# Will this change to a Trainium2 kernel pass its check?

The kernel runs 3 model parts in a row (pythia1b, helium, granmoe) on the 8 cores of one Trainium2 chip. It is written with Tile and Bass and kept as a source tree under src/, which a build step joins into one file. The check builds it, runs it in the instruction-level simulator with the race detector on, and compares the outputs with a reference. The source before the change passes.

## The change

~~~diff
--- a/src/common/rows.py
+++ b/src/common/rows.py
@@ -26,6 +26,9 @@
             if len(rows.shape) == 3 and len(out.shape) == 2:
                 out = out.rearrange("(t p) n -> p t n", p=Q)
             queue.dma_start(out=out, in_=rows)
+def both(queue, own, rows, out):
+    n = own.shape[-1]
+    return [(queue, own[:, :, 0], out[:, 0:n]), (queue, rows[:, :, 1:8].rearrange("p t r f -> p t (r f)"), out[:, n:8 * n])]
 def half(queue, tensors, out, j):
     tiles = out.rearrange("(t p) (r j f) -> t p r j f", p=Q, j=2, f=P)
     return [(queue, rows, tiles[t, :, :, j]) for t, rows in enumerate(tensors)]
--- a/src/helium/down.py
+++ b/src/helium/down.py
@@ -1,21 +1,45 @@
 from src.common import matmul
 from src.common.names import ALU, P
 from src.common.order import wait
-from src.helium.config import FF, ROWS
-def tile(k, s, d):
-    nc, p = k.nc, k.he
-    bank = k.banks.next(s)
-    pairs = [(p.w_down[f // 2][0:n, f % 2, d * P:(d + 1) * P], p.hid[f][0:n]) for f, n in enumerate(FF)]
-    done = matmul.group(k, bank, bank.f[:, 0:ROWS], pairs)
-    row, part = k.py.y[d % 2], p.part[d // 8]
-    wait(nc.vector, done)
-    bank.free = k.dve.up(nc.vector.scalar_tensor_tensor(out=part[:, d % 8, :], in0=row[:, d // 2, :], scalar=0.125, in1=bank.f[:, 0:ROWS], op0=ALU.mult, op1=ALU.add))
-    s.frees(bank.free, part, row)
-    return done
+from src.helium.config import FF, LAST, ROWS
+ONE_BY_ONE = 3
+def operands(k, d):
+    p = k.he
+    return [(p.w_down[f // 2][0:n, f % 2, d * P:(d + 1) * P], p.hid[f][0:n]) for f, n in enumerate(FF)]
+def add_residual(k, s, d, src, done, part, out, rows):
+    row = k.py.y[d % 2]
+    wait(k.nc.vector, done)
+    there = k.dve.up(k.nc.vector.scalar_tensor_tensor(out=out, in0=row[:, d // 2, rows], scalar=0.125, in1=src[:, rows], op0=ALU.mult, op1=ALU.add))
+    s.frees(there, part, row)
+    return there
+def finish(k, s, d, bank, src, done):
+    part = k.he.part[d // 8]
+    bank.free = add_residual(k, s, d, src, done, part, part[:, d % 8, :], slice(0, ROWS))
 def tiles(k, s, which):
     p = k.he
     for d in which:
-        done = tile(k, s, d)
+        bank = k.banks.next(s)
+        done = matmul.group(k, bank, bank.f[:, 0:ROWS], operands(k, d))
+        finish(k, s, d, bank, bank.f[:, 0:ROWS], done)
     s.frees(done, *p.w_down, *p.hid)
     return done
+def grid(k, s):
+    p, made = k.he, matmul.Grid(k, s, 8, ROWS)
+    pairs, n, left = [operands(k, d) for d in range(8)], len(FF), []
+    for c in range(n - ONE_BY_ONE):
+        for d, both in enumerate(pairs):
+            made.add(d, *both[c])
+    for d, both in enumerate(pairs):
+        for c in range(n - ONE_BY_ONE, n):
+            inst = made.add(d, *both[c], c == n - 1)
+        if d % 2:
+            done = k.pe.up(inst)
+            for e in (d - 1, d):
+                add_residual(k, s, e, made.out(e), done, p.part24, p.part24[:, e, :], LAST)
+                left.append((k, s, e, made.bank(e), made.out(e), done))
+            finish(*left.pop(0))
+    for one in left:
+        finish(*one)
+    s.frees(done, *p.w_down, *p.hid)
+    made.close()
 
--- a/src/helium/fold.py
+++ b/src/helium/fold.py
@@ -1,17 +1,12 @@
 from src.common import evacuate, fold
 from src.common.names import ALU
 from src.helium.config import ROWS
-def arrived(k, s):
-    p = k.he
-    s.frees(k.pool.up(k.nc.gpsimd.tensor_copy(out=p.seen[:], in_=p.recv[1][0:1, 0, 0:16])), p.seen, p.recv[1])
-def tile_on_dve(k, s, j):
-    p = k.he
-    acc = k.py.acc[0]
-    done, m = fold.parts_on_dve(k, acc, p.recv[j])
-    there = k.dve.up(k.nc.vector.tensor_tensor(out=p.own[j][:], in0=acc[:, 0, :], in1=acc[:, 1, :], op=ALU.add), after=m)
-    s.frees(done, p.recv[j])
-    s.frees(there, p.own[j], acc)
-    return there
+def last_rows(k, s):
+    p, nc, acc = k.he, k.nc, k.he.acc24
+    first, m = fold.parts_on_dve(k, acc, p.recv24)
+    there = k.dve.up(nc.vector.tensor_tensor(out=p.own24[:], in0=acc[:, 0, :], in1=acc[:, 1, :], op=ALU.add), after=m)
+    s.frees(first, p.recv24)
+    s.frees(there, p.own24, acc)
 def tile(k, s, j):
     p = k.he
     bank = k.banks.next(s)
--- a/src/helium/gate.py
+++ b/src/helium/gate.py
@@ -19,7 +19,8 @@
             if i == 0:
                 wait(nc.tensor, bank.free)
             inst = step(k, f, bank.f, i)
-    between[K - LAST](k.pe.up(inst))
+    if K - LAST in between:
+        between[K - LAST](k.pe.up(inst))
     wait(nc.tensor, *gains[K - LAST:], k.mark["weights", K - LAST])
     marks = []
     for f, bank in enumerate(banks):
--- a/src/helium/norm.py
+++ b/src/helium/norm.py
@@ -2,9 +2,9 @@
 from src.common.names import ACT, ALU
 from src.common.order import wait
 from src.helium.config import EPS, K, ROWS
-def gains(k, s, j):
+def gains(k, s, j, which=range(8)):
     nc, p = k.nc, k.he
-    marks = [k.dve.up(nc.vector.tensor_scalar_mul(p.h[j][:, r, :], k.py.y[j][:, r, :], k.col("helium_g_m", 2 * r + j))) for r in range(8)]
+    marks = [k.dve.up(nc.vector.tensor_scalar_mul(p.h[j][:, r, :], k.py.y[j][:, r, :], k.col("helium_g_m", 2 * r + j))) for r in which]
     s.frees(marks[-1], k.py.y[j])
     return marks
 def squares(k, s, j, total=None):
--- a/src/helium/plan.py
+++ b/src/helium/plan.py
@@ -1,5 +1,5 @@
 from src.common.names import BF, F32, P
-from src.helium.config import FF, ROWS, UNITS
+from src.helium.config import FF, LAST, ROWS, UNITS
 class Plan:
     def __init__(self, k):
         a = k.arena.place
@@ -13,11 +13,16 @@
         self.sq = [a("hm", 9216 + 1536 * i, f"sq{i}", [P, 4, ROWS], BF, (8, 8)) for i in range(2)]
         self.acc = [a("small", at, f"h_acc{i}", [P, 2, ROWS], F32, (8, 8)) for i, at in enumerate((9472, 1408))]
         self.sums = a("small", 11008, "h_sums", [P, ROWS], BF, (8, 8))
-        self.seen = a("small", 9472, "h_seen", [1, 16], BF, (10, 10))
         self.h = [a("part", 3072 * j, f"h{j}", [P, 8, ROWS], BF, (8, 8)) for j in range(2)]
         self.hid = [a("hid", 384 * f, f"h_hid{f}", [P, ROWS], BF, (8, 9)) for f in range(len(FF))]
         self.part = [a("part", 3072 * j, f"h_part{j}", [P, 8, ROWS], BF, (9, 10)) for j in range(2)]
         self.recv = [a("late", 3072 * j, f"h_recv{j}", [P, 8, ROWS], BF, (9, 11)) for j in range(2)]
+        n = LAST.stop - LAST.start
+        self.part24 = a("hid", 2688, "h_part24", [P, 8, n], BF, (9, 10))
+        self.recv24 = a("small", 11392, "h_recv24", [P, 8, n], BF, (0, 11))
+        self.acc24 = a("early", 23040, "h_acc24", [P, 4, n], F32, (9, 10))
+        self.own24 = a("const", 1952, "h_own24", [P, n], BF, (0, 11))
         self.own = [a("small", 7680 + 384 * j, f"h_own{j}", [P, ROWS], BF, (10, 11)) for j in range(2)]
-        self.rows = [a("mlp", 8192 + 4096 * j, f"h_rows{j}", [96, 2, 8, P], BF, (10, 11)) for j in range(2)]
+        self.rows = [a("mlp", 8192 + 512 * j, f"h_rows{j}", [96, 2, 1, P], BF, (10, 11)) for j in range(2)]
+        self.all_rows = [k.nc.dram_tensor(f"h_all_rows{j}", [96, 2, 8, P], BF) for j in range(2)]
 
--- a/src/schedule.py
+++ b/src/schedule.py
@@ -17,11 +17,11 @@
     k = Kernel(tc, ins, outs)
     setup.place(k)
     k.py, k.he, k.gr = PythiaPlan(k), HeliumPlan(k), GranmoePlan(k)
-    targets = [*k.py.recv[LATE], *k.py.recv[EARLY], *k.py.y, k.gr.y1, *k.he.recv, k.gr.recv, *k.py.first_rows, *k.he.rows, k.py.rows[EARLY]]
+    targets = [*k.py.recv[LATE], *k.py.recv[EARLY], *k.py.y, k.gr.y1, *k.he.recv, k.he.recv24, k.gr.recv, *k.py.first_rows, k.py.rows[EARLY]]
     with tc.manual_schedule():
         setup.early(k)
         first_loads(k)
-        k.x = Exchange(k, [t[:] for t in targets] + [k.py.late_rows[:, :, :, :]], 17)
+        k.x = Exchange(k, [t[:] for t in targets] + [t[:, :, :, :] for t in (k.py.late_rows, *k.he.all_rows)], 18)
         first_rows(k)
         attention_and_late_rows(k)
         late_exchange(k)
@@ -79,104 +79,112 @@
         down.grid(k, s, LATE, EVEN)
     k.x.scatter_parts(p.recv[LATE][0][:], p.part[LATE][0][:])
     with Section(k) as s:
-        down.tiles(k, s, LATE, ODD)
+        wait(k.nc.sync, down.tiles(k, s, LATE, ODD[:1]))
+        k.stream.run(s, granmoe_load.values(k), 2)
+        down.tiles(k, s, LATE, ODD[1:])
     k.x.scatter_parts(p.recv[LATE][1][:], p.part[LATE][1][:])
 def late_exchange(k):
     p = k.py
     with Section(k) as s:
-        up.tiles(k, s, EARLY, (0,))
-        wait(k.nc.vector, k.mark["hid", EARLY, 0])
+        first = up.product(k, s, EARLY, 0)
         fold.tile_on_dve(k, s, LATE, 0)
+        up.finish(k, s, EARLY, 0, *first)
         up.tiles(k, s, EARLY, (1, 2))
-        up.tiles(k, s, EARLY, (3, 4, 5, 6))
-        fold.tile(k, s, LATE, 1)
+        fold.tile_on_dve(k, s, LATE, 1)
+        up.tiles(k, s, EARLY, (3, 4, 5))
     for j in range(2):
         k.x.gather_tiles(p.y[j][:], p.own[LATE][j][:])
 def helium(k):
     nc, p = k.nc, k.py
     with Section(k) as s:
-        *product, done = up.product(k, s, EARLY, 7)
-        gains = helium_norm.gains(k, s, 0)
-        up.finish(k, s, EARLY, 7, *product, done)
+        more = [(k, s, EARLY, f, *up.product(k, s, EARLY, f)) for f in (6, 7)]
+        done = more[1][-1]
+        gains = helium_norm.gains(k, s, 0, range(2))
+        for one in more:
+            up.finish(*one)
+        gains += helium_norm.gains(k, s, 0, range(2, 8))
         odd_weights(k, s, gains[0], done)
         nc.scalar.preload_act_table(ACT.Sqrt)
         wait(nc.scalar, done)
-        total = helium_norm.squares(k, s, 0)
-        gains += helium_norm.gains(k, s, 1)
-        total = helium_norm.squares(k, s, 1, total)
+        totals = [helium_norm.squares(k, s, 0)]
         wait(nc.sync, keys.pad(k, s))
-        k.stream.run(s, granmoe_load.keys(k) + granmoe_load.projections(k) + granmoe_load.values(k), 4)
-        roots = []
-        between = {i: (lambda _, j=j: early_tile(k, s, j)) for j, i in enumerate((5, 6, 7, 8, 11, 12))}
-        between[9] = lambda _: roots.append(helium_norm.root(k, s, total))
-        between[10] = lambda _: rows.turn(k, s, p.own[LATE], (0, 1), p.rows[LATE], p.rows[LATE][:, :, 0])
+        k.stream.run(s, granmoe_load.keys(k) + granmoe_load.projections(k), 4)
+        def odd_rows(_):
+            gains.extend(helium_norm.gains(k, s, 1))
+            totals.append(helium_norm.squares(k, s, 1, totals[0]))
+        between = {6: lambda _: early_tile(k, s, 0),
+                   7: odd_rows,
+                   8: lambda _: early_tile(k, s, 1),
+                   10: lambda _: rows.turn(k, s, p.own[LATE], (0, 1), p.rows[LATE], p.rows[LATE][:, :, 0]),
+                   11: lambda _: early_tile(k, s, 2),
+                   12: lambda _: totals.append(helium_norm.root(k, s, totals[1]))}
         made = gate.products(k, s, gains, between)
-        gate.finish(k, s, made, roots[0])
+        gate.finish(k, s, made, totals[2])
     rows.send(k, p.late_rows, p.rows[LATE])
     with Section(k) as s:
-        down.tiles(k, s, EARLY, EVEN[6:])
-    k.x.scatter_parts(p.recv[EARLY][0][:], p.part[EARLY][0][:])
-    with Section(k) as s:
-        down.tiles(k, s, EARLY, ODD[:2])
-        helium_down.tiles(k, s, range(8))
+        down.tiles(k, s, EARLY, EVEN[3:6], nc.scalar)
+        helium_down.grid(k, s)
+    k.x.scatter_parts(k.he.recv24[:], k.he.part24[:])
     k.x.scatter_parts(k.he.recv[0][:], k.he.part[0][:])
     with Section(k) as s:
-        helium_down.tiles(k, s, range(8, 16))
+        helium_down.tiles(k, s, range(8, 13))
+        helium_fold.last_rows(k, s)
+        helium_down.tiles(k, s, range(13, 16))
         output.zeros(k, s)
+    k.x.send(k.gr.y1[:], k.he.own24[:], repeat="R p t -> S p R t")
+    k.x.scatter_parts(k.he.recv[1][:], k.he.part[1][:])
 def early_tile(k, s, j):
     wait(k.nc.tensor, k.mark["hid", EARLY, 7])
     down.tiles(k, s, EARLY, EVEN[j:j + 1], k.nc.scalar)
 def odd_weights(k, s, here, up_done):
     wait(k.nc.sync, here)
-    marks = k.stream.run(s, helium_load.gate_up(k, 1))
-    for half in range(2):
-        k.mark["weights", 8 + 4 * half] = marks[2 * half:2 * half + 2]
+    marks = k.stream.run(s, helium_load.gate_up(k, 1, range(4), 1), 2)
+    for r in range(4):
+        k.mark["weights", 8 + r] = marks[2 * r:2 * r + 2]
+    k.mark["weights", 12] = k.stream.run(s, helium_load.gate_up(k, 1, range(4, 8)))
     wait(k.nc.sync, up_done)
     k.stream.run(s, helium_load.down(k) + granmoe_load.output(k))
 def granmoe(k):
     p, he, out = k.py, k.he, k.outs
-    with Section(k) as s:
-        down.tiles(k, s, EARLY, ODD[2:3])
-        early = fold.tile(k, s, EARLY, 0)
-        helium_fold.tile(k, s, 0)
-        rows.turn_one(k, s, p.own[EARLY][0], p.first_rows, early)
-    k.x.send(k.gr.y1[:], he.own[0][:, LAST], repeat="R p t -> S p R t")
-    k.x.scatter_parts(he.recv[1][:], he.part[1][:])
-    rows.send_one(k, p.first_rows)
-    with Section(k) as s:
-        k.nc.scalar.preload_act_table(ACT.Sqrt)
-        down.tiles(k, s, EARLY, ODD[3:4])
-        rows.turn(k, s, he.own, (0,), he.rows[0], he.rows[0][:, :, 0])
-        down.tiles(k, s, EARLY, ODD[4:6])
+    scalar = k.nc.scalar
+    with Section(k) as s:
+        scalar.preload_act_table(ACT.Sqrt)
+        down.tiles(k, s, EARLY, EVEN[6:], scalar)
+    k.x.scatter_parts(p.recv[EARLY][0][:], p.part[EARLY][0][:])
+    with Section(k) as s:
+        turned = keys.pairs(k, s, range(6))
+        down.tiles(k, s, EARLY, ODD[:1], scalar)
         h, squared = granmoe_norm.rows(k, s)
-        down.tiles(k, s, EARLY, ODD[6:])
-        warm.fill(k, s, 8)
         root = granmoe_norm.root(k, s, squared)
         there = granmoe_project.emit(k, s, h, root)
-    with Section(k) as s:
-        helium_fold.arrived(k, s)
+        turned += keys.pairs(k, s, range(6, 12))
+        new, marks = granmoe_project.turn(k, s, there)
+        folded = helium_fold.tile(k, s, 0)
+        rows.turn(k, s, he.own, (0,), he.rows[0], he.rows[0][:, :, 0], folded)
+    rows.send(k, he.all_rows[0], he.rows[0])
+    with Section(k) as s:
+        down.tiles(k, s, EARLY, ODD[1:3], scalar)
+        there = granmoe_scores.emit(k, s, turned, *marks)
+        down.tiles(k, s, EARLY, ODD[3:5], scalar)
+        folded = helium_fold.tile(k, s, 1)
+        rows.turn(k, s, he.own, (1,), he.rows[1], he.rows[1][:, :, 0], folded)
+        there = granmoe_mix.turn(k, s, there)
+        wait(k.nc.sync, there)
+    rows.send(k, he.all_rows[1], he.rows[1])
+    with Section(k) as s:
+        early = fold.tile(k, s, EARLY, 0)
+        rows.turn_one(k, s, p.own[EARLY][0], p.first_rows, early)
+        down.tiles(k, s, EARLY, ODD[5:], scalar)
+    rows.send_one(k, p.first_rows)
     k.x.scatter_parts(p.recv[EARLY][1][:], p.part[EARLY][1][:])
-    rows.send(k, he.rows[0], he.rows[0])
-    with Section(k) as s:
-        turned = keys.pairs(k, s, range(6))
-        new, marks = granmoe_project.turn(k, s, there)
-        turned += keys.pairs(k, s, range(6, 12))
-        there = granmoe_scores.emit(k, s, turned, *marks)
-        folded = helium_fold.tile(k, s, 1)
-        there = granmoe_mix.turn(k, s, there)
-        rows.turn(k, s, he.own, (1,), he.rows[1], he.rows[1][:, :, 0], folded)
-        wait(k.nc.sync, there)
-    rows.send(k, he.rows[1], he.rows[1])
-    rows.store(k, [ENG.SP], [(k.nc.sync, p.rows[LATE][:, :, 0], out[0][192:384, 0:256]),
-                            (k.nc.sync, p.late_rows[:, :, 1:8].rearrange("p t r f -> p t (r f)"), out[0][192:384, 256:]),
-                            *rows.half(k.nc.sync, [t[:] for t in p.first_rows], out[0][0:192, :], 0),
-                            (k.nc.sync, he.rows[0][:].rearrange("p t r f -> p t (r f)"), out[1][:, 0:1024])])
+    rows.store(k, [ENG.SP], [*rows.both(k.nc.sync, p.rows[LATE], p.late_rows, out[0][192:384, :]),
+                            *(one for j in range(2) for one in rows.both(k.nc.sync, he.rows[j], he.all_rows[j], out[1][:, 1024 * j:1024 * j + 1024]))])
     with Section(k) as s:
         there = granmoe_mix.values(k, s, [there, new])
-        folded = fold.tile(k, s, EARLY, 1)
         output.project(k, s, there)
     output.send(k)
     with Section(k) as s:
+        folded = fold.tile(k, s, EARLY, 1)
         rows.turn(k, s, p.own[EARLY], (1,), p.rows[EARLY], p.rows[EARLY][:, :, 0], folded)
     rows.send(k, p.rows[EARLY], p.rows[EARLY])
 def ends(k):
@@ -186,10 +194,10 @@
         output.finish(k, s)
     k.nc.scalar.dma_start(out=k.outs[2][:, :], in_=k.gr.rows[:])
     seen(k)
-    rows.store(k, [ENG.SP], [(k.nc.sync, k.he.rows[1][:].rearrange("p t r f -> p t (r f)"), k.outs[1][:, 1024:]),
+    rows.store(k, [ENG.SP], [*rows.half(k.nc.sync, [t[:] for t in p.first_rows], k.outs[0][0:192, :], 0),
                             *rows.half(k.nc.sync, [p.rows[EARLY][:, t] for t in range(2)], k.outs[0][0:192, :], 1)])
 def seen(k):
     gr, he, p, sync = k.gr, k.he, k.py, k.nc.sync
-    tensors = [*gr.keys, gr.v, gr.w_q, gr.w_kv, gr.w_o, gr.angle_row, k.vectors[1].rows, *p.recv[EARLY], *he.recv, gr.y1, *he.rows, *p.first_rows]
+    tensors = [*gr.keys, gr.v, gr.w_q, gr.w_kv, gr.w_o, gr.angle_row, k.vectors[1].rows, *p.recv[EARLY], *he.recv, he.recv24, gr.y1, *p.first_rows]
     sync.keepalive_nop([sync.lower_ap(t[:]) for t in tensors])
 
~~~

## Review

The diff adds part24, recv24, acc24 and own24 in src/helium/plan.py, shrinks the helium rows tiles, and drops the tile seen. Which arenas and byte ranges do the neighbouring helium tiles occupy in the unmodified plan, and for which section spans are they declared live?

~~~text
$ cat -n src/helium/plan.py | sed -n '1,40p'
1	from src.common.names import BF, F32, P
2	from src.helium.config import FF, ROWS, UNITS
3	class Plan:
4	    def __init__(self, k):
5	        a = k.arena.place
6	        self.w_gate = [a("early", 28160 * j, f"w_gate{j}", [P, 8, UNITS], BF, (3, 8)) for j in range(2)]
7	        self.w_up = [a("early", 28160 * j + 14080, f"h_w_up{j}", [P, 8, UNITS], BF, (3, 8)) for j in range(2)]
8	        self.w_down = [a("mlp", 8192 * (1 + i), f"h_w_down{i}", [P, 2, 2048], BF, (8, 9)) for i in range(3)]
9	        self.w_down.append(a("mlp", 32768, "h_w_down3", [P, 1, 2048], BF, (8, 9)))
10	        self.g = [a("early", 56320 + 768 * i, f"g{i}", [P, ROWS], F32, (8, 8)) for i in range(2)]
11	        self.u = [a("early", 57856 + 768 * i, f"u{i}", [P, ROWS], F32, (8, 8)) for i in range(2)]
12	        self.root = a("early", 59392, "root", [P, ROWS], F32, (8, 8))
13	        self.sq = [a("hm", 9216 + 1536 * i, f"sq{i}", [P, 4, ROWS], BF, (8, 8)) for i in range(2)]
14	        self.acc = [a("small", at, f"h_acc{i}", [P, 2, ROWS], F32, (8, 8)) for i, at in enumerate((9472, 1408))]
15	        self.sums = a("small", 11008, "h_sums", [P, ROWS], BF, (8, 8))
16	        self.seen = a("small", 9472, "h_seen", [1, 16], BF, (10, 10))
17	        self.h = [a("part", 3072 * j, f"h{j}", [P, 8, ROWS], BF, (8, 8)) for j in range(2)]
18	        self.hid = [a("hid", 384 * f, f"h_hid{f}", [P, ROWS], BF, (8, 9)) for f in range(len(FF))]
19	        self.part = [a("part", 3072 * j, f"h_part{j}", [P, 8, ROWS], BF, (9, 10)) for j in range(2)]
20	        self.recv = [a("late", 3072 * j, f"h_recv{j}", [P, 8, ROWS], BF, (9, 11)) for j in range(2)]
21	        self.own = [a("small", 7680 + 384 * j, f"h_own{j}", [P, ROWS], BF, (10, 11)) for j in range(2)]
22	        self.rows = [a("mlp", 8192 + 4096 * j, f"h_rows{j}", [96, 2, 8, P], BF, (10, 11)) for j in range(2)]
~~~

The plan places helium tiles by arena, byte offset and a closed span: hid for spans 8 to 9, early for the weights 3 to 8, mlp 8192 onward for w_down 8 to 9. The diff adds tiles in hid, small, early and const. Which other tiles lie in those arenas across src/, and where is place defined?

~~~text
$ grep -rnE 'a\("(hid|small|early|const)"|place\(|arena|"const"|"small"|"hid"|"early"|"mlp"' src
src/schedule.py:18:    setup.place(k)
src/schedule.py:32:    k.arena.close()
src/schedule.py:88:        wait(k.nc.vector, k.mark["hid", EARLY, 0])
src/schedule.py:127:    wait(k.nc.tensor, k.mark["hid", EARLY, 7])
src/common/arena.py:4:    "const": 2752,
src/common/arena.py:6:    "small": 12064,
src/common/arena.py:7:    "mlp": 73728,
src/common/arena.py:8:    "early": 61504,
src/common/arena.py:11:    "hid": 6144,
src/common/arena.py:19:        self.guard = nc.sbuf_tensor("arena", [128, sum(REGIONS.values())], mybir.dt.uint8)
src/common/arena.py:28:    def place(self, region, at, name, shape, dtype, phases):
src/common/setup.py:5:def place(k):
src/common/setup.py:6:    place = k.arena.place
src/common/setup.py:7:    k.ident = place("const", 0, "ident", [P, P], BF, (0, 11))
src/common/setup.py:8:    k.ones = place("const", 256, "ones", [P, P], BF, (0, 11))
src/common/setup.py:9:    k.mask = place("const", 512, "mask", [96, 192], BF, (0, 3))
src/common/setup.py:10:    k.swap = place("const", 896, "swap", [64, 64], BF, (0, 2))
src/common/setup.py:11:    k.eps = place("const", 2272, "eps", [P, 2], F32, (0, 11))
src/common/vectors.py:8:        place = k.arena.place
src/common/vectors.py:13:        self.rows = place("part" if self.quad else "const", 0 if self.quad else at, "rows_" + set_name, shape, BF, (0, 1))
src/common/vectors.py:14:        self.cols = place("const", at + 256, "cols_" + set_name, [P, self.count], F32, (0, 11))
src/common/kernel.py:2:from src.common.arena import Arena
src/common/kernel.py:9:        self.arena = Arena(tc.nc)
src/pythia1b/plan.py:5:        a = k.arena.place
src/pythia1b/plan.py:6:        self.w_k = a("early", 0, "w_k", [P, K, 256], BF, (0, 2))
src/pythia1b/plan.py:7:        self.w_q = a("early", 8192, "w_q", [P, K, 256], BF, (0, 2))
src/pythia1b/plan.py:8:        self.w_v = a("early", 16384, "w_v", [P, K, 256], BF, (0, 2))
src/pythia1b/plan.py:9:        self.x = [a("early", 24576 + 4096 * i, f"x{i}", [P, 2048], BF, (0, 1)) for i in range(3)]
src/pythia1b/plan.py:10:        self.xt = a("early", 36864, "xt", [P, K, ROWS], BF, (1, 2))
src/pythia1b/plan.py:11:        self.ha = a("early", 49152, "ha", [P, K, ROWS + 2], BF, (1, 2))
src/pythia1b/plan.py:13:        self.w_o = a("mlp", 0, "w_o", [P, 2, 2048], BF, (0, 10))
src/pythia1b/plan.py:14:        self.w_up = [a("mlp", 8192 * (1 + i), f"w_up{i}", [P, 4, 1024], BF, (0, 6)) for i in range(4)]
src/pythia1b/plan.py:15:        self.w_down = [a("mlp", 8192 * (5 + i), f"w_down{i}", [P, 2, 2048], BF, (0, 10)) for i in range(4)]
src/pythia1b/plan.py:26:        self.folded = a("const", 1632, "folded", [P, 14, 2], F32, (2, 6))
src/pythia1b/plan.py:27:        self.up_bias = a("const", 1760, "up_bias", [P, FF_TILES, 2], F32, (2, 6))
src/pythia1b/plan.py:28:        self.soft = a("const", 1536, "soft", [Q, 4, 4], F32, (3, 4))
src/pythia1b/plan.py:29:        self.bias = a("const", 1600, "bias_od", [P, 2], F32, (0, 11))
src/pythia1b/plan.py:44:        self.hid = [[a("hid", 3072 * (1 - h) + 384 * f, f"hid{h}{f}", [P, HALF], BF, (4, 5) if h else (6, 10)) for f in range(FF_TILES)] for h in range(2)]
src/pythia1b/plan.py:47:        self.recv[0] = [a(*at, f"recv0{j}", [P, 8, HALF], BF, life) for j, (at, life) in enumerate(((("att", 2304), (7, 11)), (("mlp", 24576), (10, 11))))]
src/pythia1b/plan.py:49:        self.own = [[a("small", 6144 + 768 * (1 - h) + 384 * j, f"own{h}{j}", [P, HALF], BF, (5, 11)) for j in range(2)] for h in range(2)]
(88 lines in all)
~~~

The output showed that Arena.place is in src/common/arena.py line 28, with region sizes from line 4, and listed part of the tenants. hid is shared with pythia hid tiles (4,5) and (6,10). Does Arena refuse overlaps, and what orders a new tenant after the old one?

~~~text
$ cat -n src/common/arena.py | sed -n '1,75p'
1	from concourse import mybir
2	from src.common.names import BF, F32
3	REGIONS = {
4	    "const": 2752,
5	    "late": 12288,
6	    "small": 12064,
7	    "mlp": 73728,
8	    "early": 61504,
9	    "hm": 12352,
10	    "att": 14592,
11	    "hid": 6144,
12	    "part": 12288,
13	    "tail": 5120,
14	}
15	class Arena:
16	    def __init__(self, nc):
17	        self.nc = nc
18	        self.base, at = (nc.sbuf_base + 31) // 32 * 32, 0
19	        self.guard = nc.sbuf_tensor("arena", [128, sum(REGIONS.values())], mybir.dt.uint8)
20	        self.guard.__enter__()
21	        self.start = {}
22	        for name, size in REGIONS.items():
23	            self.start[name] = at
24	            at += size
25	        self.placed = []
26	    def close(self):
27	        self.guard.__exit__(None, None, None)
28	    def place(self, region, at, name, shape, dtype, phases):
29	        size = {BF: 2, F32: 4}[dtype]
30	        for n in shape[1:]:
31	            size *= n
32	        assert at % 32 == 0 and at + size <= REGIONS[region], (name, at, size, REGIONS[region])
33	        lo = self.start[region] + at
34	        for other, a, b, life in self.placed:
35	            if lo < b and a < lo + size:
36	                assert phases[0] > life[1] or life[0] > phases[1], f"{name} {phases} meets {other} {life}"
37	        self.placed.append((name, lo, lo + size, phases))
38	        return self.nc.alloc_sbuf_tensor_at(name, shape, dtype, offset=self.base + lo)
~~~

The list of tenants named src/common/arena.py, and the diff sends through k.x with targets grown by recv24 and two DRAM tensors. Without the class Exchange the count 18 in the diff stays unjudged. How many semaphores does Exchange hold, what do scatter_parts, send and gather_tiles increment, and who waits?

~~~text
$ cat -n src/common/exchange.py | sed -n '1,80p'
1	from concourse import bass
2	from concourse.replica_groups import get_cc_xor_peer_info
3	from src.common.names import CORES, ENG
4	ALL = [list(range(CORES))]
5	ARMS = 128
6	class Exchange:
7	    def __init__(self, k, targets, slots):
8	        self.k = k
9	        self.guard = k.tc.collective(replica_groups=ALL, shared_outs=targets, sems=slots)
10	        self.cc = self.guard.__enter__()
11	        self.slot = 0
12	    def close(self):
13	        self.guard.__exit__(None, None, None)
14	    def send(self, dst, src, **pattern):
15	        sem = self.cc.sems[self.slot]
16	        self.slot += 1
17	        inc = self.cc.remote_dma_broadcast_einops(dst, src, remote_sem=sem, **pattern)
18	        self.cc.wait_inc(sem, inc, acquire=[dst])
19	    def scatter_parts(self, dst, src):
20	        self.send(dst, src, rearrange="R p S t -> S p R t")
21	    def gather_tiles(self, dst, src):
22	        self.send(dst, src, repeat="R p t -> S p R t")
23	    def send_home(self, whole, pairs):
24	        sem = self.cc.sems[self.slot]
25	        self.slot += 1
26	        for arm in self.k.tc.SwitchCoreId([ENG.Pool], n=ARMS):
27	            rank = arm.logical % CORES
28	            if rank:
29	                peer = get_cc_xor_peer_info(arm.logical, rank)
30	                to = dict(rid=peer.peer_routing_id, pnc=peer.peer_pid, write_sem=sem.sem)
31	                pieces = [([bass.Src(src)], [bass.Dst(dst, **to)]) for dst, src in pairs(rank)]
32	                self.cc.remote_dma_fused([bass.RemoteDMATransfer(dma_engine_mask=peer.peer_dma_mask, pieces=pieces)])
33	            else:
34	                masks = (get_cc_xor_peer_info(arm.logical + r, r).peer_dma_mask for r in range(1, CORES))
35	                self.cc.wait_inc(sem, sum(mask.bit_count() for mask in masks), acquire=whole)
36	    def at_home(self, *engines):
37	        for arm in self.k.tc.SwitchCoreId(engines, n=ARMS):
38	            if arm.logical % CORES == 0:
39	                yield
~~~

Arena.place asserts disjoint phases for overlapping bytes but orders nothing itself; Exchange.send takes one semaphore slot each and announces its arrivals by wait_inc with acquire=[dst]. The diff moves granmoe_load.values earlier in src/schedule.py. What precedes it, which loads and tiles run there, and from which modules?

~~~text
$ cat -n src/schedule.py | sed -n '1,80p'
1	from src.common import rows, setup, warm
2	from src.common.exchange import Exchange
3	from src.common.kernel import Kernel
4	from src.common.names import ACT, ENG
5	from src.common.order import Section, wait
6	from src.granmoe import keys, load as granmoe_load, mix as granmoe_mix, norm as granmoe_norm, output, project as granmoe_project
7	from src.granmoe import rotation, scores as granmoe_scores
8	from src.granmoe.plan import Plan as GranmoePlan
9	from src.helium import down as helium_down, fold as helium_fold, gate, load as helium_load, norm as helium_norm
10	from src.helium.config import LAST
11	from src.helium.plan import Plan as HeliumPlan
12	from src.pythia1b import down, fold, load, mix, norm, project, scores, tables, up
13	from src.pythia1b.config import EARLY, LATE
14	from src.pythia1b.plan import Plan as PythiaPlan
15	EVEN, ODD = range(0, 16, 2), range(1, 16, 2)
16	def run(tc, ins, outs):
17	    k = Kernel(tc, ins, outs)
18	    setup.place(k)
19	    k.py, k.he, k.gr = PythiaPlan(k), HeliumPlan(k), GranmoePlan(k)
20	    targets = [*k.py.recv[LATE], *k.py.recv[EARLY], *k.py.y, k.gr.y1, *k.he.recv, k.gr.recv, *k.py.first_rows, *k.he.rows, k.py.rows[EARLY]]
21	    with tc.manual_schedule():
22	        setup.early(k)
23	        first_loads(k)
24	        k.x = Exchange(k, [t[:] for t in targets] + [k.py.late_rows[:, :, :, :]], 17)
25	        first_rows(k)
26	        attention_and_late_rows(k)
27	        late_exchange(k)
28	        helium(k)
29	        granmoe(k)
30	        ends(k)
31	        k.x.close()
32	    k.arena.close()
33	def first_loads(k):
34	    with Section(k) as s:
35	        load.rows(k, s)
36	        k.nc.scalar.preload_act_table(ACT.Sqrt)
37	        k.stream.batch(s, k.small[5], load.angles(k) + granmoe_load.angles(k), k.nc.scalar)
38	        k.stream.batch(s, k.small[0], k.vectors[0].loads(), k.nc.sync)
39	        k.stream.batch(s, k.small[1], k.vectors[1].loads(), k.nc.sync)
40	        wait(k.nc.gpsimd, k.mark["x", 2])
41	        s.frees(k.pool.up(k.nc.gpsimd.memset(k.py.seen[:], 0.0)), k.py.seen)
42	def first_rows(k):
43	    load.own_columns(k)
44	    with Section(k) as s:
45	        for name, marks in zip(("w_k", "w_q", "w_v"), (k.stream.run(s, w) for w in load.projections(k))):
46	            for i, mark in enumerate(marks):
47	                k.mark[name, i] = mark
48	        k.stream.run(s, load.weights(k))
49	        vectors, more = norm.emit(k, s)
50	        project.emit(k, s, vectors, more)
51	def attention_and_late_rows(k):
52	    p = k.py
53	    with Section(k) as s:
54	        k.stream.run(s, helium_load.gate_up(k, 0, range(4)))
55	        k.stream.run(s, helium_load.gate_up(k, 0, range(4, 8), 1), 2)
56	        rest = scores.emit(k, s)
57	        k.nc.scalar.preload_act_table(ACT.Gelu_apprx_tanh)
58	        late = up.Late(k, s)
59	        late.steps(2)
60	        project.turn_values(k, s)
61	        for one in rest:
62	            scores.divide(k, s, *one)
63	        late.steps(2)
64	        mix.turn(k, s, LATE)
65	        late.steps(2)
66	        mix.values(k, s, LATE)
67	        late.steps(1)
68	        mix.turn(k, s, EARLY)
69	        late.steps(1)
70	        mix.values(k, s, EARLY)
71	        late.finish()
72	        s.frees(k.mark["scores"], p.q, p.k)
73	    with Section(k) as s:
74	        tables.residual(k, s)
75	        rotation.spread(k, s)
76	    rotation.emit(k)
77	    granmoe_mix.halves(k)
78	    with Section(k) as s:
79	        down.grid(k, s, LATE, EVEN)
80	    k.x.scatter_parts(p.recv[LATE][0][:], p.part[LATE][0][:])
~~~

Line 80 and the earlier sections show that gate_up already takes a range and a step, and that LATE exchange follows down.grid. Line 8 names src/granmoe/plan.py, which the diff leaves unchanged. Which bytes and phases hold gr.v, y1, recv and keys, against small 11392, early 23040, mlp 8192 and the earlier value load?

~~~text
$ cat -n src/granmoe/plan.py | sed -n '1,60p'
1	from src.common.names import BF, F32, P
2	from src.granmoe.config import K, KEYS, OLD, PAIRS, ROWS, RUN
3	class Plan:
4	    def __init__(self, k):
5	        a = k.arena.place
6	        self.w_q = a("tail", 0, "g_w_q", [P, K, P], BF, (0, 10))
7	        self.w_kv = a("tail", 2048, "g_w_kv", [P, K, P], BF, (0, 10))
8	        self.rot = a("tail", 4096, "g_rot", [P, 3, P], BF, (0, 10))
9	        self.sel = a("small", 9472, "g_sel", [P, 2, P], BF, (0, 6))
10	        self.swp = a("small", 9984, "g_swp", [P, 2, P], BF, (0, 6))
11	        self.angles = a("tail", 4864, "g_angles", [P, 64], BF, (5, 6))
12	        self.angle_row = a("tail", 4992, "g_angle_row", [1, 64], BF, (0, 6))
13	        self.w_o = a("mlp", 36864, "g_w_o", [P, 1024], BF, (8, 10))
14	        self.keys = [a("hm", 3072 * j, f"g_keys{j}", [P, 24, 64], BF, (8, 9)) for j in range(3)]
15	        self.v = a("att", 5376, "g_v", [P, 64 * (PAIRS * RUN + 1)], BF, (5, 10))
16	        self.halves = a("const", 1856, "g_halves", [P, 2 * ROWS], BF, (0, 11))
17	        self.kt = a("early", 0, "g_kt", [P, PAIRS, KEYS], BF, (9, 10))
18	        self.y1 = a("small", 0, "g_y1", [P, K, ROWS], BF, (0, 11))
19	        self.sq = a("early", 14720, "g_sq", [P, K, ROWS], BF, (10, 10))
20	        self.h = a("early", 15104, "g_h", [P, K, ROWS], BF, (10, 10))
21	        self.root = a("early", 15488, "g_root", [P, ROWS], F32, (10, 10))
22	        self.qkv = a("early", 15584, "g_qkv", [P, 2, ROWS], BF, (10, 10))
23	        self.qb = a("early", 15680, "g_qb", [P, PAIRS * 52], BF, (10, 10))
24	        self.vn = a("early", 21152, "g_vn", [ROWS, P], BF, (10, 10))
25	        self.p = a("early", 21440, "g_p", [48, OLD + KEYS], BF, (10, 10))
26	        self.fresh = a("early", 17728, "g_fresh", [ROWS, 48], BF, (10, 10))
27	        self.pt = a("early", 20672, "g_pt", [P, RUN, 48], BF, (10, 10))
28	        self.mix = a("early", 18016, "g_mix", [P, 2, ROWS], BF, (10, 10))
29	        self.y2 = a("early", 18112, "g_y2", [P, K, ROWS], BF, (11, 11))
30	        self.rows = a("early", 18496, "g_rows", [ROWS, 1024], BF, (11, 11))
31	        self.soft = a("early", 20544, "g_soft", [48, 4], F32, (10, 10))
32	        self.diagonal = a("early", 20576, "g_diagonal", [48, 48], BF, (10, 10))
33	        self.recv = a("small", 3072, "g_recv", [P, 8, 192], BF, (0, 11))
~~~

The plan showed v at att 5376 for phases 5 to 10, y1 at small 0 for 0 to 11, and g_p at early 21440, whose end against 23040 is still open. h_rows leaves the shared targets for DRAM. How do turn, send, send_one and store in src/common/rows.py address and wait for rows?

~~~text
$ cat -n src/common/rows.py | sed -n '1,60p'
1	from src.common import evacuate, transpose
2	from src.common.names import P
3	Q = 96
4	def turn_one(k, s, own, tensors, *marks):
5	    bank = k.banks.next(s)
6	    done = transpose.into(k, bank, [(bank.b[0:Q, P * t:P * (t + 1)], own[:, Q * t:Q * (t + 1)]) for t in range(2)], P, *marks)
7	    for t, rows in enumerate(tensors):
8	        s.frees(evacuate.copy(k, k.nc.vector, bank, done, rows[:, 0], bank.b[0:Q, P * t:P * (t + 1)]), rows)
9	    s.frees(done, own)
10	def send_one(k, tensors):
11	    k.x.send_home([rows[:] for rows in tensors], lambda r: [(rows[:, r], rows[:, 0]) for rows in tensors])
12	def turn(k, s, own, which, rows, out, *marks):
13	    nc, n = k.nc, len(which)
14	    bank = k.banks.next(s)
15	    pairs = [(bank.b[0:Q, P * (n * t + i):P * (n * t + i + 1)], own[j][:, Q * t:Q * (t + 1)]) for t in range(2) for i, j in enumerate(which)]
16	    done = transpose.into(k, bank, pairs, P, *marks)
17	    src = bank.b[0:Q, 0:2 * P * n].rearrange("p (t f) -> p t f", t=2)
18	    there = evacuate.copy(k, nc.vector, bank, done, out, src)
19	    s.frees(done, *(own[j] for j in which))
20	    s.frees(there, rows)
21	def send(k, dst, src):
22	    k.x.send_home([dst[:, :, :, :]], lambda r: [(dst[:, t, r, :], src[:, t, 0, :]) for t in range(2)])
23	def store(k, engines, stores):
24	    for _ in k.x.at_home(*engines):
25	        for queue, rows, out in stores:
26	            if len(rows.shape) == 3 and len(out.shape) == 2:
27	                out = out.rearrange("(t p) n -> p t n", p=Q)
28	            queue.dma_start(out=out, in_=rows)
29	def half(queue, tensors, out, j):
30	    tiles = out.rearrange("(t p) (r j f) -> t p r j f", p=Q, j=2, f=P)
31	    return [(queue, rows, tiles[t, :, :, j]) for t, rows in enumerate(tensors)]
~~~

send gives each rank its own slot of dst and acquires the whole of dst; with dst now h_all_rows in DRAM, remote writes into mlp 8192 vanish and home keeps slot 0 locally. Next, odd_weights slices marks in pairs after stream.run with 2. Where are run, gate_up, the weights marks and tile_on_dve defined?

~~~text
$ grep -rnE '"weights"|def gate_up|def run|def batch|class Stream|class Grid|class Section|return marks|def tile_on_dve|acc\[|def parts_on_dve|def values|def pad|gr\.v\b|p\.v\[|between|self\.acc |OLD =|KEYS =|OLD, |KEYS, ' src
src/schedule.py:16:def run(tc, ins, outs):
src/schedule.py:110:        between = {i: (lambda _, j=j: early_tile(k, s, j)) for j, i in enumerate((5, 6, 7, 8, 11, 12))}
src/schedule.py:111:        between[9] = lambda _: roots.append(helium_norm.root(k, s, total))
src/schedule.py:112:        between[10] = lambda _: rows.turn(k, s, p.own[LATE], (0, 1), p.rows[LATE], p.rows[LATE][:, :, 0])
src/schedule.py:113:        made = gate.products(k, s, gains, between)
src/schedule.py:133:        k.mark["weights", 8 + 4 * half] = marks[2 * half:2 * half + 2]
src/schedule.py:193:    tensors = [*gr.keys, gr.v, gr.w_q, gr.w_kv, gr.w_o, gr.angle_row, k.vectors[1].rows, *p.recv[EARLY], *he.recv, gr.y1, *he.rows, *p.first_rows]
src/common/stream.py:3:class Stream:
src/common/stream.py:15:    def batch(self, s, count, loads, queue):
src/common/stream.py:20:    def run(self, s, loads, depth=LANES):
src/common/order.py:25:class Section:
src/common/fold.py:5:def parts_on_dve(k, acc, recv):
src/common/fold.py:7:    first = k.dve.up(nc.vector.tensor_tensor(out=acc[:], in0=recv[:, 0:4, :], in1=recv[:, 4:8, :], op=ALU.add))
src/common/fold.py:8:    return first, k.dve.up(nc.vector.tensor_tensor(out=acc[:, 0:2, :], in0=acc[:, 0:2, :], in1=acc[:, 2:4, :], op=ALU.add), after=first)
src/common/matmul.py:10:class Grid:
src/pythia1b/mix.py:22:def values(k, s, half):
src/pythia1b/mix.py:26:        pairs = [(p.v[0:n, j, m * P:(m + 1) * P], p.pt[half][0:n, j, :]) for j, n in key_tiles(half)]
src/pythia1b/norm.py:71:    return marks
src/pythia1b/project.py:44:    there = evacuate.copy(k, nc.vector, bank, done, p.v[:].rearrange("p i e -> p (i e)"), bank.b[:, 0:6 * P])
src/pythia1b/plan.py:51:        self.acc = [a("early", 29824, "acc0", [P, 4, HALF], F32, (10, 10)), a("early", 56320, "acc1", [P, 4, HALF], F32, (6, 6))]
src/pythia1b/fold.py:5:def tile_on_dve(k, s, half, j):
src/pythia1b/fold.py:7:    recv, out, acc = p.recv[half][j], p.own[half][j], p.acc[half]
src/pythia1b/fold.py:10:    m = k.dve.up(nc.vector.tensor_tensor(out=acc[:, 0, :], in0=acc[:, 0, :], in1=acc[:, 1, :], op=ALU.add), after=m)
src/pythia1b/fold.py:11:    there = k.dve.up(nc.vector.scalar_tensor_tensor(out=out[:], in0=acc[:, 0, :], scalar=p.bias[:, j:j + 1], in1=p.xct[:, j, columns(half)], op0=ALU.add, op1=ALU.add), after=m)
src/granmoe/mix.py:3:from src.granmoe.config import OLD, PAIRS, ROWS, RUN
src/granmoe/mix.py:27:def values(k, s, there):
src/granmoe/mix.py:34:            nc.tensor.matmul(bank.f[:, 8 * i:8 * i + 4 * n], lhsT=p.v[:, at:at + P], rhs=p.pt[:, o:o + n, 4 * i:4 * i + 4], start=i + o == 0, stop=False, skip_group_check=True)
src/granmoe/mix.py:47:    return marks
src/granmoe/config.py:3:OLD, KEYS = 320, 321
src/granmoe/plan.py:2:from src.granmoe.config import K, KEYS, OLD, PAIRS, ROWS, RUN
src/granmoe/scores.py:3:from src.granmoe.config import KEYS, OLD, PAIRS
src/granmoe/load.py:16:def values(k):
src/granmoe/load.py:17:    t = k.gr.v
src/granmoe/keys.py:17:def pad(k, s):
src/granmoe/keys.py:19:    k.dve.up(memset(p.v[:, -64:], 0.0))
src/helium/norm.py:9:    return marks
src/helium/norm.py:14:        sq, acc = p.sq[c % 2], p.acc[min(c, 1)]
src/helium/norm.py:19:        k.mark["sq", c % 2] = total = k.dve.up(nc.vector.tensor_tensor(out=acc[:], in0=sq[:, 0:2, :], in1=sq[:, 2:4, :], op=ALU.add))
src/helium/norm.py:21:            total = k.dve.up(nc.vector.tensor_tensor(out=p.acc[0][:], in0=p.acc[0][:], in1=acc[:], op=ALU.add), after=total)
src/helium/norm.py:23:        total = k.dve.up(nc.vector.tensor_tensor(out=p.sums[:], in0=p.acc[0][:, 0, :], in1=p.acc[0][:, 1, :], op=ALU.add), after=total)
(51 lines in all)
~~~

That grep gave OLD 320 and KEYS 321, so g_p ends at 21440 + 2 x 641 = 22722, below acc24 at 23040, and named src/common/stream.py; gate_up was cut off. Does Stream.run return one mark per load at any depth, and what guards its lanes and the overwritten tiles?

~~~text
$ cat -n src/common/stream.py | sed -n '1,50p'
1	from src.common.order import Count, wait
2	LANES = 8
3	class Stream:
4	    def __init__(self, k):
5	        self.nc = k.nc
6	        self.lanes = [Count(k.tc, f"lane{i}") for i in range(LANES)]
7	        self.marks = []
8	    def load(self, s, tensor, dst, src, depth=LANES):
9	        queue = self.nc.sync
10	        wait(queue, *(self.marks[-n] for n in {depth, LANES} if n <= len(self.marks)))
11	        mark = self.lanes[len(self.marks) % LANES].up(queue.dma_start(out=dst, in_=src), by=16)
12	        self.marks.append(mark)
13	        s.frees(mark, tensor)
14	        return mark
15	    def batch(self, s, count, loads, queue):
16	        for _, dst, src in loads:
17	            mark = count.up(queue.dma_start(out=dst, in_=src), by=16)
18	        s.frees(mark, *(tensor for tensor, _, _ in loads))
19	        return mark
20	    def run(self, s, loads, depth=LANES):
21	        return [self.load(s, tensor, dst, src, depth) for tensor, dst, src in loads]
~~~

run returns one mark per load at any depth, and a load waits on the eighth mark back, and on the one depth back, where there are that many and the mark is of the current section; s.frees records the load's mark for its tensor. src/common/order.py line 25 defines Section. What does leaving a Section order?

~~~text
$ cat -n src/common/order.py | sed -n '1,70p'
1	class Count:
2	    def __init__(self, tc, name):
3	        self.name, self.sem = name, tc.alloc_semaphore(name)
4	        self.n = 0
5	        self.entry = 0
6	        self.seen = {}
7	    def up(self, inst, after=None, by=1):
8	        if after is not None and after[1] > after[0].entry:
9	            inst.wait_op(after[0].sem, after[1] - after[0].entry, "sem-ge")
10	        inst.then_inc(self.sem, by)
11	        self.n += by
12	        return self, self.n
13	def flat(marks):
14	    for mark in marks:
15	        if isinstance(mark, list):
16	            yield from flat(mark)
17	        elif mark is not None:
18	            yield mark
19	def wait(engine, *marks):
20	    for mark in flat(marks):
21	        count, value = mark
22	        if value > count.entry and value > count.seen.get(engine, 0):
23	            engine.wait_ge(count.sem, value - count.entry)
24	            count.seen[engine] = value
25	class Section:
26	    def __init__(self, k):
27	        self.k, self.done, self.last, self.constants = k, {}, {}, {}
28	    def __enter__(self):
29	        for count in self.k.counts:
30	            count.entry = count.n
31	            count.seen = {}
32	        self.guard = self.k.tc.tile_critical(done=self.done)
33	        self.guard.__enter__()
34	        self.banks = {}
35	        self.k.section = self
36	        return self
37	    def frees(self, mark, *tensors):
38	        count, value = mark
39	        assert value > count.entry, "a mark from before this section"
40	        for t in tensors:
41	            before = self.last.get((t.name, count.name))
42	            self.last[t.name, count.name] = (count, max(value, before[1] if before else 0), t)
43	    def __exit__(self, *exc):
44	        if exc[0] is None:
45	            for bank in self.banks.values():
46	                for mark in flat([bank.free]):
47	                    if mark[1] > mark[0].entry:
48	                        self.frees(mark, bank.tensor)
49	            for count, value, t in self.last.values():
50	                self.done.setdefault((count.sem, value - count.entry), []).append(t[:])
51	            for count in self.k.counts:
52	                if count.n > count.entry:
53	                    self.done.setdefault((count.sem, count.n - count.entry), [])
54	            if self.done:
55	                self.done[next(iter(self.done))].extend(t[:] for t in self.constants.values())
56	            self.k.section = None
57	        return self.guard.__exit__(*exc)
~~~

Section sets each count's entry (line 30), wait and Count.up skip marks from before it (lines 22 and 8), and Section hands tensors named in frees to tile_critical. The diff keeps keys.pairs and project.turn in one section and puts scores.emit in the next, so the marks handed to it become void. Do pairs, turn and emit in src/granmoe free each tile that a later section reads?

~~~text
$ grep -rnE 'frees\(|def (turn|pairs|emit|pad|rows|keys|values|root|half|pair)\(|out=p\.|wait\(|return' src/granmoe
src/granmoe/mix.py:10:def turn(k, s, there):
src/granmoe/mix.py:13:    wait(nc.tensor, bank.free, there)
src/granmoe/mix.py:18:    wait(nc.vector, done)
src/granmoe/mix.py:20:    k.dve.up(nc.vector.tensor_tensor(out=p.pt[:], in0=bank.f[:, 0:at].rearrange("p (r n) -> p r n", n=N), in1=mask, op=ALU.mult))
src/granmoe/mix.py:24:    s.frees(done, p.p, p.diagonal)
src/granmoe/mix.py:25:    s.frees(there, p.pt, p.fresh, p.halves)
src/granmoe/mix.py:26:    return there
src/granmoe/mix.py:27:def values(k, s, there):
src/granmoe/mix.py:30:    wait(nc.tensor, bank.free, there)
src/granmoe/mix.py:39:        wait(engine, done)
src/granmoe/mix.py:42:            there = count.up(copy(out=p.mix[64 * g:64 * g + 64, o].rearrange("e (i d) -> e i d", d=2), in_=src))
src/granmoe/mix.py:44:        s.frees(there, p.mix)
src/granmoe/mix.py:46:    s.frees(done, p.pt, p.v, p.fresh, p.vn)
src/granmoe/mix.py:47:    return marks
src/granmoe/norm.py:4:def rows(k, s):
src/granmoe/norm.py:6:    squared = k.act.up(nc.scalar.activation(out=p.sq[:], in_=p.y1[:], func=ACT.Square))
src/granmoe/norm.py:8:    h = k.dve.up(nc.vector.tensor_tensor(out=p.h[:], in0=p.y1[:], in1=gain, op=ALU.mult))
src/granmoe/norm.py:9:    s.frees(h, p.y1, p.h)
src/granmoe/norm.py:10:    s.frees(squared, p.y1)
src/granmoe/norm.py:11:    return h, squared
src/granmoe/norm.py:12:def root(k, s, squared):
src/granmoe/norm.py:17:    s.frees(summed, p.sq)
src/granmoe/norm.py:18:    s.frees(there, p.root)
src/granmoe/norm.py:19:    return there
src/granmoe/output.py:9:    s.frees(k.mark["qb0"], p.qb, p.vn)
src/granmoe/output.py:17:    s.frees(done, p.mix, p.w_o)
src/granmoe/output.py:18:    s.frees(sent, p.recv)
src/granmoe/output.py:26:    wait(nc.vector, done)
src/granmoe/output.py:28:    bank.free = there = k.dve.up(nc.vector.scalar_tensor_tensor(out=p.y2[:], in0=summed, scalar=RESIDUAL, in1=p.y1[:], op0=ALU.mult, op1=ALU.add))
src/granmoe/output.py:29:    s.frees(done, p.recv)
src/granmoe/output.py:30:    s.frees(there, p.y1, p.y2)
src/granmoe/output.py:35:        s.frees(turned, p.y2)
src/granmoe/output.py:36:        s.frees(evacuate.copy(k, engine, bank, turned, p.rows[:, 512 * h:512 * h + 512], bank.b[0:ROWS, 0:512]), p.rows)
src/granmoe/project.py:5:def emit(k, s, h, root):
src/granmoe/project.py:10:    wait(nc.vector, done, root)
src/granmoe/project.py:12:    bank.free = k.dve.up(nc.vector.tensor_tensor(out=p.qkv[:], in0=bank.f[:, 0:2 * ROWS].rearrange("p (i b) -> p i b", i=2), in1=factors, op=ALU.mult))
src/granmoe/project.py:13:    s.frees(done, p.h, p.w_q, p.w_kv)
src/granmoe/project.py:14:    s.frees(bank.free, p.root, p.qkv)
src/granmoe/project.py:15:    return bank.free
src/granmoe/project.py:16:def turn(k, s, there):
(83 lines in all)
~~~

emit in src/granmoe/project.py frees qkv, root, h and weights, but the listing stopped at turn, line 16, and showed nothing of keys.pairs. Who writes, frees and awaits kt, qb, vn and qkv, and also the hid and weights marks, now that sections split?

~~~text
$ grep -rnE '\.(kt|qb|vn|qkv)\b|mark\["(hid|weights|qb0)"|def gate_up|def pairs' src
src/schedule.py:88:        wait(k.nc.vector, k.mark["hid", EARLY, 0])
src/schedule.py:127:    wait(k.nc.tensor, k.mark["hid", EARLY, 7])
src/schedule.py:133:        k.mark["weights", 8 + 4 * half] = marks[2 * half:2 * half + 2]
src/pythia1b/up.py:50:    k.mark["hid", half, f] = k.mark["pre", f % 4] = there
src/granmoe/mix.py:36:    done = k.pe.up(nc.tensor.matmul(out, lhsT=p.vn[:], rhs=p.fresh[:].rearrange("b (i n) -> b i n", n=4), start=False, stop=True, skip_group_check=True))
src/granmoe/mix.py:46:    s.frees(done, p.pt, p.v, p.fresh, p.vn)
src/granmoe/output.py:7:    k.dve.up(memset(p.vn[:, 64:], 0.0))
src/granmoe/output.py:8:    k.mark["qb0"] = k.dve.up(memset(p.qb[:], 0.0))
src/granmoe/output.py:9:    s.frees(k.mark["qb0"], p.qb, p.vn)
src/granmoe/project.py:12:    bank.free = k.dve.up(nc.vector.tensor_tensor(out=p.qkv[:], in0=bank.f[:, 0:2 * ROWS].rearrange("p (i b) -> p i b", i=2), in1=factors, op=ALU.mult))
src/granmoe/project.py:14:    s.frees(bank.free, p.root, p.qkv)
src/granmoe/project.py:21:        nc.tensor.matmul(bank.f[:, ROWS * g:ROWS * (g + 1)], lhsT=p.rot[:, g, :], rhs=p.qkv[:, 0, :], start=True, stop=True)
src/granmoe/project.py:22:    done = k.pe.up(nc.tensor.matmul(bank.f[:, 2 * ROWS:3 * ROWS], lhsT=p.rot[0:64, 2, :], rhs=p.qkv[0:64, 1, :], start=True, stop=True))
src/granmoe/project.py:25:    vdone = k.pe.up(nc.tensor.transpose(vbank.b[0:ROWS, 0:64], p.qkv[64:128, 1, :], k.use(k.ident)[64:128, 64:128]))
src/granmoe/project.py:27:    vbank.free = k.act.up(nc.scalar.copy(out=p.vn[:, 0:64], in_=vbank.b[0:ROWS, 0:64]))
src/granmoe/project.py:32:        wait(engine, done, k.mark["qb0"])
src/granmoe/project.py:34:        count.up(copy(out=p.qb[r].rearrange("p (b c) -> p b c", c=52)[:, :, 2 * d:2 * d + 2], in_=src))
src/granmoe/project.py:36:        marks.append(count.up(copy(out=p.kt[r, :, 320], in_=src)))
src/granmoe/project.py:37:        s.frees(marks[-1], p.qb, p.kt)
src/granmoe/project.py:39:    s.frees(done, p.rot, p.qkv)
src/granmoe/project.py:40:    s.frees(vdone, p.qkv)
src/granmoe/project.py:41:    s.frees(vbank.free, p.vn)
src/granmoe/plan.py:17:        self.kt = a("early", 0, "g_kt", [P, PAIRS, KEYS], BF, (9, 10))
src/granmoe/plan.py:22:        self.qkv = a("early", 15584, "g_qkv", [P, 2, ROWS], BF, (10, 10))
src/granmoe/plan.py:23:        self.qb = a("early", 15680, "g_qb", [P, PAIRS * 52], BF, (10, 10))
src/granmoe/plan.py:24:        self.vn = a("early", 21152, "g_vn", [ROWS, P], BF, (10, 10))
src/granmoe/scores.py:11:        inst = nc.tensor.matmul(out, lhsT=p.qb[:, 48 * i:48 * i + 48], rhs=p.kt[:, i, :], start=i == 0, stop=i == PAIRS - 1)
src/granmoe/scores.py:17:    s.frees(done, p.qb, p.kt)
src/granmoe/keys.py:13:    there = evacuate.copy(k, nc.scalar if i % 2 else nc.vector, bank, done, p.kt[:, i, 0:320], bank.f[:, 0:320])
src/granmoe/keys.py:15:    s.frees(there, p.kt)
src/granmoe/keys.py:23:def pairs(k, s, which):
src/helium/gate.py:23:    wait(nc.tensor, *gains[K - LAST:], k.mark["weights", K - LAST])
src/helium/load.py:4:def gate_up(k, j, which=range(8), n=4):
~~~

The complete list showed that turn frees qb, kt and vn at project.py lines 37 to 41, keys.py line 15 frees kt, and output.py line 9 frees zeroed qb and vn, which likely keeps the order across the split sections. It did not show who awaits weights marks 8 to 11. Does the changed kernel pass the check?

## Verdict

1. The change moves helium's gathered rows from mlp to DRAM, adds a last-rows exchange, computes helium's down tiles 0 to 7 as a grid, loads v earlier and reorders sections.
2. Memory: part24 spans hid 2688 to 3072, past h_hid; own24 starts at const 1952, where halves ends; recv24 starts at small 11392, where h_sums ends; acc24 at early 23040 lies above g_p, which ends at 22722. pythia1b/plan.py was seen in part; Arena.place asserts disjoint phases where bytes overlap.
3. Rows: remote writes into mlp 8192 are gone; rows.send fills DRAM slots r, slot 0 stays in SBUF, and send_home acquires the whole target.
4. The second EARLY scatter lands at mlp 24576, over h_w_down2. The fold of recv[1] now precedes that scatter, likely proving that every peer ended helium down.
5. Marks void across sections: qb, kt, vn, qkv, pt and fresh are freed (project.py 37 to 41, keys.py 15, mix.py 24 to 25), so section entry likely orders them.
6. Within a section a stream load waits on the eighth mark back where that mark is of the section, and run returns one mark per load, so pairs index correctly.
7. Open: Grid's banks, gate's use of marks 8 to 11, the engine behind hid 6 and 7, and what pythia down.tiles returns before the v load. The v load and the scatter of step 4 weigh most; both likely come out ordered.

Forecast: passes.

## The check

~~~text
tile_stack_pythia1b_helium_granmoe.py: 49 modules, 1657 lines
Relative error of output 0 in the simulator: 3.685e-03
Relative error of output 1 in the simulator: 4.546e-03
Relative error of output 2 in the simulator: 4.597e-03
1 passed
~~~

## What the pass rests on

The changed kernel passed, so the forecast held; the earlier lines did not show who awaits the weights marks 8 to 11 that odd_weights now sets one row at a time. src/helium/gate.py awaits mark K - LAST at line 23 of the source before the change, line 24 after it. Which line awaits the others, and before which reads?

~~~text
$ cat -n src/helium/gate.py | sed -n '1,50p'
1	from src.common.names import ACT, ALU, P
2	from src.common.order import wait
3	from src.helium.config import FF, K, ROWS
4	LAST = 4
5	def step(k, f, out, i):
6	    nc, p, n = k.nc, k.he, FF[f]
7	    j, r = divmod(i, 8)
8	    for h, w in enumerate((p.w_gate, p.w_up)):
9	        inst = nc.tensor.matmul(out[0:n, ROWS * h:ROWS * (h + 1)], lhsT=w[j][:, r, P * f:P * f + n], rhs=p.h[j][:, r, :], start=i + h == 0, stop=i == K - 1, skip_group_check=True)
10	    return inst
11	def products(k, s, gains, between):
12	    nc, p = k.nc, k.he
13	    banks = k.banks.hold(s, len(FF))
14	    for i in range(K - LAST):
15	        if i in between:
16	            between[i](k.pe.up(inst))
17	        wait(nc.tensor, gains[i], k.mark.get(("weights", i)))
18	        for f, bank in enumerate(banks):
19	            if i == 0:
20	                wait(nc.tensor, bank.free)
21	            inst = step(k, f, bank.f, i)
22	    if K - LAST in between:
23	        between[K - LAST](k.pe.up(inst))
24	    wait(nc.tensor, *gains[K - LAST:], k.mark["weights", K - LAST])
25	    marks = []
26	    for f, bank in enumerate(banks):
27	        for i in range(K - LAST, K):
28	            inst = step(k, f, bank.f, i)
29	        marks.append(k.pe.up(inst))
30	    s.frees(marks[-1], *p.w_gate, *p.w_up, *p.h)
31	    k.banks.release(banks)
32	    return list(zip(banks, marks))
33	def scale(k, f, bank, done, root):
34	    nc, p, n = k.nc, k.he, FF[f]
35	    g, u = p.g[f % 2], p.u[f % 2]
36	    wait(nc.vector, done, root, k.mark.get(("g", f % 2)))
37	    m = k.dve.up(nc.vector.tensor_tensor(out=g[0:n], in0=bank.f[0:n, 0:ROWS], in1=p.root[0:n], op=ALU.mult))
38	    wait(nc.scalar, m)
39	    b = k.act.up(nc.scalar.activation(out=g[0:n], in_=g[0:n], func=ACT.Silu))
40	    bank.free = k.dve.up(nc.vector.tensor_tensor(out=u[0:n], in0=bank.f[0:n, ROWS:2 * ROWS], in1=p.root[0:n], op=ALU.mult))
41	    return b, bank.free
42	def multiply(k, s, f, *marks):
43	    nc, p, n = k.nc, k.he, FF[f]
44	    g, u = p.g[f % 2], p.u[f % 2]
45	    wait(nc.vector, *marks)
46	    there = k.dve.up(nc.vector.tensor_tensor(out=p.hid[f][0:n], in0=g[0:n], in1=u[0:n], op=ALU.mult))
47	    k.mark["g", f % 2] = there
48	    s.frees(there, p.hid[f], g, u, p.root)
49	def finish(k, s, made, root):
50	    before = None
~~~

Line 17 of src/helium/gate.py awaits k.mark.get(("weights", i)) before each of steps 0 to 11, so it consumes marks 8 to 11, and line 9 reads w_gate[1] and w_up[1] just after. Does the race detector report the odd weight loads once that mark is no longer awaited?

The change loads the first four odd rows of the gate and up weights one row at a time and sets marks 8 to 11 for them; the other four rows come under mark 12. At steps 8 to 11, line 17 of gate.py holds the tensor engine until both loads of that step's row have landed. Without the mark, line 17 awaits gains[i], a vector-engine mark, which does not follow the loads issued at stream.py line 11. The matmuls of line 9 at steps 8 to 11 then read w_gate[1] and w_up[1] unordered with those DMA writes: likely a data race, or a read of unwritten bytes if a load is late.

~~~diff
--- a/src/helium/gate.py
+++ b/src/helium/gate.py
@@ -14,7 +14,7 @@
     for i in range(K - LAST):
         if i in between:
             between[i](k.pe.up(inst))
-        wait(nc.tensor, gains[i], k.mark.get(("weights", i)))
+        wait(nc.tensor, gains[i])
         for f, bank in enumerate(banks):
             if i == 0:
                 wait(nc.tensor, bank.free)
~~~

The build should succeed; the run likely stops with RaceCondition between a matmul read of h_w_up1 or w_gate1 at gate.py line 9 and the sync-queue load at stream.py line 11.

~~~text
tile_stack_pythia1b_helium_granmoe.py: 49 modules, 1657 lines
E   concourse.bass_interp.WorkerRaceCondition: Worker process crashed during simulation: 1 (exit code 1), 2 (exit code 1), 3 (exit code 1), 4 (exit code 1), 5 (exit code 1), 6 (exit code 1), 7 (exit code 1), 8 (exit code 1)
E   Worker 1 raised bass_rust.RaceCondition: Single-core race (core 0)
E   READ(timed_kernel/w_gate1_196) without proper synchronization with prior op WRITE(timed_kernel/w_gate1_196) that updates lane3 to 80, but this READ only waited on lane3 >= 64. The prior op is SDMA packets on HWDGE queue of SP (qSPDynamicHW) engines 0,1,2,3,4,5,6,7,8,9,10,11,12,13,14,15 (#47 on engine 0).
E   Prior Instruction I-1655 :  SP DMACopy wait:S[Pool_88]>=10 out=[dt.bfloat16@timed_kernel/w_gate1_196_set:[[7040, 128], [1, 880]]] in=[dt.bfloat16@helium_w_gate_set+112640:[[880, 128], [1, 880]]] queue=qSPDynamicHW mode=Copy oob_is_err=True cce_op=AluOpType.bypass single_packet=False ant_dge_precooked=True  update:S[lane3]+=16 layer=timed_kernel
E   Current Instruction I-1875 :  PE Matmult wait:S[DMAHOSTGEN2_88]>=16 out=[dt.float32@bank5_set:[[512, 128], [1, 192]]] in=[dt.bfloat16@timed_kernel/h1_214_set:[[1536, 128], [1, 192]], dt.bfloat16@timed_kernel/w_gate1_196_set:[[7040, 128], [1, 128]]] start_tensor_calc=False stop_tensor_calc=False tile_size=(128, 128) tile_position=(0, 0)  layer=timed_kernel
E   Prior WRITE AP: PhysicalAccessPattern(ap=[[7040, 128], [1, 880]], offset=0, dtype=dt.bfloat16, dynamic_ap_info=None, memref='timed_kernel/w_gate1_196', memsetref='timed_kernel/w_gate1_196_set', shape_register=None, bass_ap=None)
E   Current READ AP: PhysicalAccessPattern(ap=[[7040, 128], [1, 128]], offset=0, dtype=dt.bfloat16, dynamic_ap_info=None, memref='timed_kernel/w_gate1_196', memsetref='timed_kernel/w_gate1_196_set', shape_register=None, bass_ap=None)
E   Shadow view of prior WRITE:1106
E   Shadow view of current READ:1257
E   Prior Instruction Traceback:
E     File "test_sim_stack_pythia1b_helium_granmoe.py", line 1161, in test_tile_stack_pythia1b_helium_granmoe
E       _rtest()
E     File "test_sim_stack_pythia1b_helium_granmoe.py", line 867, in test_tile_stack_pythia1b_helium_granmoe
E       _ret = tile_stack_pythia1b_helium_granmoe_kernel(tc, ins, outs)
E     File "src/main.py:15, in tile_stack_pythia1b_helium_granmoe_kernel
E       schedule__run(tc, ins, outs)
E     File "src/schedule.py:28, in schedule__run
E       schedule__helium(k)
E     File "src/schedule.py:106, in schedule__helium
E       schedule__odd_weights(k, s, gains[0], done)
E     File "src/schedule.py:141, in schedule__odd_weights
E       marks = k.stream.run(s, helium_load__gate_up(k, 1, range(4), 1), 2)
E     File "src/common/stream.py:21, in run
E       return [self.load(s, tensor, dst, src, depth) for tensor, dst, src in loads]
E     File "src/common/stream.py:11, in load
E       mark = self.lanes[len(self.marks) % common_stream__LANES].up(queue.dma_start(out=dst, in_=src), by=16)
E   Current Instruction Traceback:
E     File "test_sim_stack_pythia1b_helium_granmoe.py", line 1161, in test_tile_stack_pythia1b_helium_granmoe
E       _rtest()
E     File "test_sim_stack_pythia1b_helium_granmoe.py", line 867, in test_tile_stack_pythia1b_helium_granmoe
E       _ret = tile_stack_pythia1b_helium_granmoe_kernel(tc, ins, outs)
E     File "src/main.py:15, in tile_stack_pythia1b_helium_granmoe_kernel
E       schedule__run(tc, ins, outs)
E     File "src/schedule.py:28, in schedule__run
E       schedule__helium(k)
E     File "src/schedule.py:121, in schedule__helium
E       made = helium_gate__products(k, s, gains, between)
E     File "src/helium/gate.py:21, in helium_gate__products
E       inst = helium_gate__step(k, f, bank.f, i)
E     File "src/helium/gate.py:9, in helium_gate__step
E       inst = nc.tensor.matmul(out[0:n, helium_config__ROWS * h:helium_config__ROWS * (h + 1)], lhsT=w[j][:, r, common_names__P * f:common_names__P * f + n], rhs=p.h[j][:, r, :], start=i + h == 0, stop=i == helium_config__K - 1, skip_group_check=True)
E   caused by RuntimeError: in instruction I-1875: OpDebugInfo(OpDebugInfoData { op_name: None, tensorizer_id: None, filename: Some("tile_stack_pythia1b_helium_granmoe.py"), lineno: Some(910), bass_funcname: Some("helium_gate__step"), kernel_name: Some("test_tile_stack_pythia1b_helium_granmoe:timed_kernel"), 
E   (The other workers' errors are in this exception's `raised`, and on stderr.)
1 failed
~~~

## Why

In src/schedule.py the change loads the first four odd rows of helium's gate and up weights singly and sets marks 8 to 11, which line 17 of src/helium/gate.py awaits before the matmuls of steps 8 to 11. With that mark taken from line 17, worker 1 raised RaceCondition: a PE matmul read w_gate1 at offset 0 having waited only for lane3 >= 64, while the SP queue's load brings lane3 to 80. The report concerns row 0, so the run does not isolate marks 9 to 11; nor do the runs isolate the move of helium's gathered rows to DRAM or the reordered scatters. In these runs, the kernels whose gate steps awaited every mark set for the odd weight loads passed, and the one that kept only the wait for mark 12 failed on a read of w_gate1.

Read before the verdict: src/helium/plan.py:1-40, src/common/arena.py:1-75, src/common/exchange.py:1-80, src/schedule.py:1-80, src/granmoe/plan.py:1-60, src/common/rows.py:1-60, src/common/stream.py:1-50, src/common/order.py:1-70.
